# Will this change to a Trainium2 kernel pass its check?

The kernel runs 3 model parts in a row (beit, dsv2, gptneo) on the 8 cores of one Trainium2 chip. It is written with Tile and Bass and kept as a source tree under src/, which a build step joins into one file. The check builds it, runs it in the instruction-level simulator with the race detector on, and compares the outputs with a reference. The source before the change passes.

## The change

~~~diff
--- a/src/beit/finish.py
+++ b/src/beit/finish.py
@@ -1,15 +1,14 @@
 from concourse import mybir
 from src.common.consts import first_column
+from src.common.norms import inv_root
+from src.common.pe import accumulate, turn
 from src.dsv2 import latents
 ALU = mybir.AluOpType
-ACT = mybir.ActivationFunctionType
 SUM = (1, 2, 4, 5)
 def piece(nc, arena, c, t, s, p):
     ls, g = first_column("beit_ls_m"), first_column("dsv2_g_a")
     y, part, ks = arena.bank(SUM[p], 128), (t.yall0, t.yall1, t.yall2, t.yall3)[p], slice(2 * p, 2 * p + 2)
-    for r in range(8):
-        mm = nc.tensor.matmul(y, c.eye[:], part[:, r, :, :], start=r == 0, stop=r == 7)
-    mm.then_inc(s.pe, 1)
+    accumulate(nc, y, ((c.eye[:], part[:, r, :, :]) for r in range(8))).then_inc(s.pe, 1)
     nc.vector.wait_ge(s.pe, p + 1)
     for k in (2 * p, 2 * p + 1):
         last = nc.vector.scalar_tensor_tensor(t.y0T[:, 0, k, :], y[:, (k % 2) * 64:(k % 2 + 1) * 64], c.cols_a[:, ls + k:ls + k + 1],
@@ -42,23 +41,17 @@
     nc.gpsimd.wait_ge(s.dve, 10)
     nc.gpsimd.tensor_copy(t.y0T[:, 1, :, :], t.y0T[:, 0, :, :]).then_inc(s.pool, 1)
     nc.scalar.wait_ge(s.pe, 5)
-    nc.scalar.activation(t.rinv[:], arena.bank(6, 64), ACT.Ln, bias=c.eps6[:], scale=1.0 / 1024).then_inc(s.act, 1)
-    nc.scalar.wait_ge(s.act, 1)
-    nc.scalar.activation(t.rinv[:], t.rinv[:], ACT.Exp, scale=-0.5).then_inc(s.act, 1)
+    inv_root(nc, s, 0, t.rinv[:], arena.bank(6, 64), c.eps6[:], 1.0 / 1024)
     nc.vector.wait_ge(s.act, 2)
     for n, h in enumerate((t.h00, t.h01)):
         nc.vector.tensor_tensor(h[:], t.y0T[:, 0, n * 4:n * 4 + 4, :], t.rinv[:, :].unsqueeze(1).broadcast_to([128, 4, 64]),
                                 ALU.mult).then_inc(s.dve, 1)
     r = d.small[0:64, 0:1]
-    nc.scalar.activation(r, arena.bank(7, 1, rows=64), ACT.Ln, bias=c.eps6[0:64, :], scale=1.0 / 1024).then_inc(s.act, 1)
-    nc.scalar.wait_ge(s.act, 3)
-    nc.scalar.activation(r, r, ACT.Exp, scale=-0.5).then_inc(s.act, 1)
+    inv_root(nc, s, 2, r, arena.bank(7, 1, rows=64), c.eps6[0:64, :], 1.0 / 1024)
     return 7, 4, 14, 1
 def natural(nc, arena, c, t, s):
     tp = arena.bank16(3)
-    for k in range(8):
-        turn = nc.tensor.transpose(tp[0:64, k * 128:(k + 1) * 128], t.y0T[:, 0, k, :], c.eye[:])
-    turn.then_inc(s.pe, 1)
+    turn(nc, tp, (t.y0T[:, 0, k, :] for k in range(8)), c.eye).then_inc(s.pe, 1)
     nc.vector.wait_ge(s.pe, 1)
     nc.vector.tensor_copy(t.y0[:], tp[0:64, :]).then_inc(s.dve, 1)
     return 1, 0, 1, 0
--- a/src/beit/norm_in.py
+++ b/src/beit/norm_in.py
@@ -1,4 +1,5 @@
 from concourse import mybir
+from src.common.norms import inv_root
 from src.common.order import NUMBER
 from src.common.sems import RING
 from src.common.warm import warm
@@ -14,9 +15,7 @@
     nc.vector.wait_ge(s.dve, OF_STATS[i])
     nc.vector.bn_aggr(t.aggr[:, i, :], t.stats[:, i, :, :]).then_inc(s.dve, 1)
     nc.scalar.wait_ge(s.dve, OF_MEAN[i])
-    nc.scalar.activation(rstd, var, ACT.Ln, bias=c.eps6[:]).then_inc(s.act, 1)
-    nc.scalar.wait_ge(s.act, 2 * i + 1)
-    nc.scalar.activation(rstd, rstd, ACT.Exp, scale=-0.5).then_inc(s.act, 1)
+    inv_root(nc, s, 2 * i, rstd, var, c.eps6[:])
 def centre(nc, arena, c, t, s, i):
     nc.vector.wait_ge(s.act, 2 * i + 2)
     nc.vector.tensor_scalar(t.h[:, i, :], t.x[:, i, :], t.aggr[:, i, 0:1], t.small[:, i:i + 1],
--- a/src/beit/out_proj.py
+++ b/src/beit/out_proj.py
@@ -1,7 +1,9 @@
 from concourse import mybir
 from src.beit.config import TILES
 from src.common.consts import first_column
+from src.common.norms import inv_root
 from src.common.order import NUMBER
+from src.common.pe import turn
 from src.common.sems import RING
 ALU = mybir.AluOpType
 ACT = mybir.ActivationFunctionType
@@ -42,17 +44,12 @@
     nc.vector.wait_ge(s.dve, dve + 1)
     nc.vector.scalar_tensor_tensor(var, gap, gap, both[:, 1:2], ALU.mult, ALU.add).then_inc(s.dve, 1)
     nc.scalar.wait_ge(s.dve, dve + 2)
-    nc.scalar.activation(var, var, ACT.Ln, bias=c.eps6[:]).then_inc(s.act, 1)
-    nc.scalar.wait_ge(s.act, act + 1)
-    nc.scalar.activation(var, var, ACT.Exp, scale=-0.5).then_inc(s.act, 1)
+    inv_root(nc, s, act, var, var, c.eps6[:])
     nc.vector.wait_ge(s.act, act + 2)
     nc.vector.tensor_scalar(t.hn[:], t.x1[:], both[:, 0:1], var, ALU.subtract, ALU.mult).then_inc(s.dve, 1)
     nc.tensor.wait_ge(s.dve, dve + 3)
-    for k in range(4):
-        tp = arena.bank16((7, 3)[k // 2])
-        turn = nc.tensor.transpose(tp[:, k % 2 * 128:k % 2 * 128 + 128], t.hn[:, k * 128:(k + 1) * 128], c.eye[:])
-        if k % 2:
-            turn.then_inc(s.pe, 1)
+    for p in range(2):
+        turn(nc, arena.bank16((7, 3)[p]), (t.hn[:, k * 128:(k + 1) * 128] for k in (2 * p, 2 * p + 1)), c.eye).then_inc(s.pe, 1)
     for p, hs in enumerate((t.hs0, t.hs1)):
         tp = arena.bank16((7, 3)[p])
         (nc.scalar, nc.vector)[p].wait_ge(s.pe, pe + 2 + p)
@@ -69,9 +66,7 @@
 def turn_residual(nc, arena, c, t, s, at):
     pe, act, dve, pool = at
     xt = arena.bank(0)
-    for k in range(4):
-        turn = nc.tensor.transpose(xt[:, k * 128:(k + 1) * 128], t.x1[:, k * 128:(k + 1) * 128], c.eye32[:])
-    turn.then_inc(s.pe, 1)
+    turn(nc, xt, (t.x1[:, k * 128:(k + 1) * 128] for k in range(4)), c.eye32).then_inc(s.pe, 1)
     nc.vector.wait_ge(s.pe, pe + 1)
     nc.vector.tensor_tensor(t.x1bT[:].rearrange("p (n k) t -> p k n t", n=2), xt.rearrange("p (k n t) -> p k n t", k=4, n=2),
                             t.bls[:].rearrange("p (n k) -> p k n", n=2).unsqueeze(3).broadcast_to([128, 4, 2, 64]), ALU.add).then_inc(s.dve, 1)
--- a/src/beit/qkv.py
+++ b/src/beit/qkv.py
@@ -3,6 +3,7 @@
 from src.beit.norm_in import ON_ACT
 from src.common.consts import first_column, keep_columns, turn_columns
 from src.common.order import NUMBER
+from src.common.pe import accumulate
 from src.common.sems import RING
 ALU = mybir.AluOpType
 ACT = mybir.ActivationFunctionType
@@ -36,9 +37,7 @@
         nc.tensor.wait_ge(s.ring[load % RING], 16 * (load // RING + 1))
     if r > 3:
         return pe, act
-    for k in range(8):
-        mm = nc.tensor.matmul(arena.bank(5)[:, r * 128:(r + 1) * 128], t.hT[:, k, r * 128:(r + 1) * 128], t.wv[:, k, :],
-                              start=k == 0, stop=k == 7)
+    mm = accumulate(nc, arena.bank(5)[:, r * 128:(r + 1) * 128], ((t.hT[:, k, r * 128:(r + 1) * 128], t.wv[:, k, :]) for k in range(8)))
     if r < 3:
         return pe, act
     mm.then_inc(s.pe, 1)
--- a/src/common/norms.py
+++ b/src/common/norms.py
@@ -1,12 +1,7 @@
 from concourse import mybir
-ALU = mybir.AluOpType
 ACT = mybir.ActivationFunctionType
-def row_stats(nc, stats, aggr, x, width=1024):
-    n = width // 512
-    for i in range(n):
-        nc.vector.bn_stats(stats[:, i, :], x[:, i * 512:(i + 1) * 512])
-    nc.vector.bn_aggr(aggr, stats)
-def inv_sqrt(nc, out, var, eps, scale=1.0):
-    nc.scalar.activation(out, var, ACT.Ln, bias=eps, scale=scale)
-    nc.scalar.activation(out, out, ACT.Exp, scale=-0.5)
+def inv_root(nc, s, act, out, src, eps, scale=1.0):
+    nc.scalar.activation(out, src, ACT.Ln, bias=eps, scale=scale).then_inc(s.act, 1)
+    nc.scalar.wait_ge(s.act, act + 1)
+    nc.scalar.activation(out, out, ACT.Exp, scale=-0.5).then_inc(s.act, 1)
 
--- /dev/null
+++ b/src/common/pe.py
@@ -0,0 +1,17 @@
+def accumulate(nc, out, terms):
+    terms = list(terms)
+    for i, (w, x) in enumerate(terms):
+        mm = nc.tensor.matmul(out, w, x, start=i == 0, stop=i == len(terms) - 1)
+    return mm
+def turn(nc, out, blocks, eye):
+    at = 0
+    for block in blocks:
+        rows = block.shape[0]
+        last = nc.tensor.transpose(out[0:block.shape[1], at:at + rows], block, eye[0:rows, 0:rows])
+        at += rows
+    return last
+def empty(nc, s, on_act, dst, src):
+    if on_act:
+        return nc.scalar.copy(dst, src).then_inc(s.act, 1)
+    return nc.vector.tensor_copy(dst, src).then_inc(s.dve, 1)
+
--- a/src/common/softmax.py
+++ b/src/common/softmax.py
@@ -1,4 +1,5 @@
 from concourse import mybir
+from src.common.pe import turn
 from src.common.warm import warm
 ALU = mybir.AluOpType
 ACT = mybir.ActivationFunctionType
@@ -36,9 +37,7 @@
             if n >= 2:
                 nc.tensor.wait_ge(*evac[n - 2])
             tp = arena.bank16(turned[n % 2])
-            for r in range(w // 128):
-                turn = nc.tensor.transpose(tp[:, r * 128:(r + 1) * 128], pn[:, r * 128:(r + 1) * 128], c.eye[:])
-            turn.then_inc(s.pe, 1)
+            turn(nc, tp, (pn[:, r * 128:(r + 1) * 128] for r in range(w // 128)), c.eye).then_inc(s.pe, 1)
             pe += 1
             of_turn = pe
             if (n + 1) % group == 0 and n + 1 + (ahead - 1) * group < count:
--- a/src/dsv2/down.py
+++ b/src/dsv2/down.py
@@ -1,4 +1,5 @@
 from src.common.order import NUMBER
+from src.common.pe import accumulate, empty, turn
 from src.common.sems import RING
 from src.dsv2.config import HID_TILES, PIECES
 def last_tokens(nc, arena, t, s):
@@ -15,9 +16,7 @@
 def turn_last(nc, arena, c, t, s):
     tp = arena.bank16(5)
     nc.tensor.wait_ge(s.dve, 1)
-    for j in range(4):
-        turn = nc.tensor.transpose(tp[:, j * 128:(j + 1) * 128], t.y16r[:, j * 128:(j + 1) * 128], c.eye[:])
-    turn.then_inc(s.pe, 1)
+    turn(nc, tp, (t.y16r[:, j * 128:(j + 1) * 128] for j in range(4)), c.eye).then_inc(s.pe, 1)
     nc.vector.wait_ge(s.pe, 2)
     nc.vector.tensor_copy(t.y16s[:].rearrange("p (q j) t -> p j q t", q=4),
                           tp[:, 0:512].rearrange("p (j q t) -> p j q t", j=4, q=4)[:, :, :, 16:32]).then_inc(s.dve, 1)
@@ -29,13 +28,11 @@
         out = arena.bank(r % 4, 2 * n)
         for m in range(2):
             at = (2 * r + m) * 128
-            for kk, k in enumerate(HID_TILES):
-                mm = nc.tensor.matmul(out[:, m * n:(m + 1) * n], t.wd[0:k, kk, at:at + 128], t.hid[0:k, kk, first:first + n],
-                                      start=kk == 0, stop=kk == 6)
+            mm = accumulate(nc, out[:, m * n:(m + 1) * n], ((t.wd[0:k, kk, at:at + 128], t.hid[0:k, kk, first:first + n])
+                                                            for kk, k in enumerate(HID_TILES)))
         mm.then_inc(s.pe, 1)
         (nc.vector, nc.scalar)[r % 2].wait_ge(s.pe, i + 1)
-        copy = nc.scalar.copy if r % 2 else nc.vector.tensor_copy
-        copy(ysrc[:, r, :], out).then_inc((s.dve, s.act)[r % 2], 1)
+        empty(nc, s, r % 2 == 1, ysrc[:, r, :], out)
         count[r % 2] += 1
     return len(receivers), count[1], count[0], 0
 
--- a/src/dsv2/experts.py
+++ b/src/dsv2/experts.py
@@ -1,5 +1,7 @@
 from concourse import mybir
+from src.common.norms import inv_root
 from src.common.order import NUMBER
+from src.common.pe import accumulate
 from src.common.sems import RING
 from src.dsv2.config import HID_TILES
 ALU = mybir.AluOpType
@@ -9,17 +11,12 @@
     for part in {0: (f"w{name}0",), 3: (f"w{name}1",), 5: (f"s{name}1",)}.get(j, ()):
         load = NUMBER["dsv2." + part]
         nc.tensor.wait_ge(s.ring[load % RING], 16 * (load // RING + 1))
-    for m, xg in enumerate((t.xg0, t.xg1)):
-        for r in range(8):
-            mm = nc.tensor.matmul(out, w[:, 2 * r + m, j * 128:j * 128 + n], xg[:, r, :], start=m == 0 and r == 0, stop=m == 1 and r == 7)
-    return mm
+    return accumulate(nc, out, ((w[:, 2 * r + m, j * 128:j * 128 + n], xg[:, r, :]) for m, xg in enumerate((t.xg0, t.xg1)) for r in range(8)))
 def inverse_root(nc, arena, c, t, s):
     ss = arena.bank(4, 384)
     nc.tensor.matmul(ss, c.ones32[0:8, :], t.ssall[:], start=True, stop=True).then_inc(s.pe, 1)
     nc.scalar.wait_ge(s.pe, 3)
-    nc.scalar.activation(t.rst[:], ss, ACT.Ln, bias=c.eps6[:], scale=1.0 / 2048).then_inc(s.act, 1)
-    nc.scalar.wait_ge(s.act, 1)
-    nc.scalar.activation(t.rst[:], t.rst[:], ACT.Exp, scale=-0.5).then_inc(s.act, 1)
+    inv_root(nc, s, 0, t.rst[:], ss, c.eps6[:], 1.0 / 2048)
     nc.vector.wait_ge(s.act, 2)
     for i in range(2):
         nc.vector.tensor_tensor(t.rstg[:, i, :], t.rst[:], t.gates[:, i, :], ALU.mult).then_inc(s.dve, 1)
--- a/src/dsv2/finish.py
+++ b/src/dsv2/finish.py
@@ -1,22 +1,18 @@
 from concourse import mybir
+from src.common import pe
 from src.dsv2.config import PIECES
 ALU = mybir.AluOpType
 def add_up(nc, arena, c, t, s, p):
     first, n = PIECES[p]
     y, part = arena.bank(4 + p, 2 * n), (t.yall0, t.yall1)[p]
-    for r in range(8):
-        mm = nc.tensor.matmul(y, c.eye[:], part[:, r, :], start=r == 0, stop=r == 7)
-    mm.then_inc(s.pe, 1)
+    pe.accumulate(nc, y, ((c.eye[:], part[:, r, :]) for r in range(8))).then_inc(s.pe, 1)
     nc.vector.wait_ge(s.pe, 1)
     nc.vector.tensor_tensor((t.y1T0, t.y1T1)[p][:], y.rearrange("p (m c) -> p m c", m=2), t.x2T[:, :, first:first + n], ALU.add).then_inc(s.dve, 1)
     return 1, 0, 1, 0
 def turn(nc, arena, c, t, s, p):
     n, y1T, y1n, tp = PIECES[p][1], (t.y1T0, t.y1T1)[p], (t.y1n0, t.y1n1)[p], arena.bank16(6 + p)
-    for a in range(n // 128):
-        for m in range(2):
-            mm = nc.tensor.transpose(tp[:, a * 256 + m * 128:a * 256 + m * 128 + 128], y1T[:, m, a * 128:(a + 1) * 128], c.eye[:])
-    mm.then_inc(s.pe, 1)
+    pe.turn(nc, tp, (y1T[:, m, a * 128:(a + 1) * 128] for a in range(n // 128) for m in range(2)), c.eye).then_inc(s.pe, 1)
     nc.vector.wait_ge(s.pe, 1)
-    nc.vector.tensor_copy(y1n[:], tp[:, 0:2 * n].rearrange("p (a c) -> p a c", c=256)).then_inc(s.dve, 1)
+    pe.empty(nc, s, False, y1n[:], tp[:, 0:2 * n].rearrange("p (a c) -> p a c", c=256))
     return 1, 0, 1, 0
 
--- a/src/dsv2/latents.py
+++ b/src/dsv2/latents.py
@@ -1,5 +1,6 @@
 from concourse import mybir
 from src.common.consts import first_column
+from src.common.norms import inv_root
 from src.common.order import NUMBER
 from src.common.sems import RING
 ALU = mybir.AluOpType
@@ -23,9 +24,7 @@
     nc.scalar.activation(k512, root, ACT.Square, scale=512.0 ** -0.5).then_inc(s.act, 1)
     nc.scalar.activation(t.latn[:], lat, ACT.Square, accum_out=total).then_inc(s.act, 1)
     nc.scalar.wait_ge(s.act, 2)
-    nc.scalar.activation(total, total, ACT.Ln, bias=c.eps6[0:64, :], scale=k512).then_inc(s.act, 1)
-    nc.scalar.wait_ge(s.act, 3)
-    nc.scalar.activation(total, total, ACT.Exp, scale=-0.5).then_inc(s.act, 1)
+    inv_root(nc, s, 2, total, total, c.eps6[0:64, :], k512)
     nc.vector.scalar_tensor_tensor(t.ktmp[:, 0, :], rot, root, t.kcs[:, 0:64], ALU.mult, ALU.mult)
     nc.vector.scalar_tensor_tensor(t.ktmp[:, 1, 0:32], rot[:, 32:64], root, t.kcs[:, 64:96], ALU.mult, ALU.mult)
     nc.vector.scalar_tensor_tensor(t.ktmp[:, 1, 32:64], rot[:, 0:32], root, t.kcs[:, 96:128], ALU.mult, ALU.mult).then_inc(s.dve, 1)
--- a/src/dsv2/lift.py
+++ b/src/dsv2/lift.py
@@ -1,4 +1,5 @@
 from src.common.order import NUMBER
+from src.common.pe import accumulate, empty
 from src.common.sems import RING
 from src.dsv2.attention import scale_residual
 def run(nc, arena, c, t, s):
@@ -9,21 +10,17 @@
     nc.tensor.wait_ge(s.ring[load % RING], 16 * (load // RING + 1))
     for h in range(2):
         out = arena.bank(3 + h, 384)
-        for k in range(4):
-            mm = nc.tensor.matmul(out, t.lift[:, k, h * 256:h * 256 + 128], t.lat[:, 2:8, k, :], start=k == 0, stop=k == 3)
-        mm.then_inc(s.pe, 1)
+        accumulate(nc, out, ((t.lift[:, k, h * 256:h * 256 + 128], t.lat[:, 2:8, k, :]) for k in range(4))).then_inc(s.pe, 1)
         nc.scalar.wait_ge(s.pe, h + 1)
-        nc.scalar.copy(t.kn[:, h, :], out).then_inc(s.act, 1)
+        empty(nc, s, True, t.kn[:, h, :], out)
     nc.tensor.wait_ge(s.dve, 1)
     for j in range(3):
         out = arena.bank((5, 6, 3)[j], 256)
         if j == 2:
             nc.tensor.wait_ge(s.act, 1)
-        for k in range(4):
-            v = t.lift[:, k, :].rearrange("p (h c) -> p h c", h=2)[:, :, 128:256]
-            mm = nc.tensor.matmul(out, t.latv[:, k, j * 128:(j + 1) * 128], v, start=k == 0, stop=k == 3)
-        mm.then_inc(s.pe, 1)
+        v = t.lift[:].rearrange("p k (h c) -> p k h c", h=2)[:, :, :, 128:256]
+        accumulate(nc, out, ((t.latv[:, k, j * 128:(j + 1) * 128], v[:, k, :, :]) for k in range(4))).then_inc(s.pe, 1)
         nc.vector.wait_ge(s.pe, 3 + j)
-        nc.vector.tensor_copy(t.v[:, j, :], out).then_inc(s.dve, 1)
+        empty(nc, s, False, t.v[:, j, :], out)
     return 5, 2, 4, 0
 
--- a/src/dsv2/weights.py
+++ b/src/dsv2/weights.py
@@ -1,9 +1,9 @@
 from concourse import mybir
 from src.common.consts import first_column
 from src.common.order import NUMBER
+from src.common.pe import empty, turn
 from src.common.sems import RING
 ALU = mybir.AluOpType
-ACT = mybir.ActivationFunctionType
 def diagonals(nc, c, t, s):
     g = first_column("dsv2_g_a")
     for k in range(8):
@@ -23,9 +23,7 @@
         nc.tensor.matmul(out, t.diag[:, k, :], t.wqr[:, k, :], start=True, stop=False)
         nc.tensor.matmul(out, t.diag[:, 8 + k, :], t.wqr[:, 8 + k, :], start=False, stop=True).then_inc(s.pe, 1)
         (nc.scalar, nc.vector)[k % 2].wait_ge(s.pe, k + 1)
-        copy = nc.vector.tensor_copy if k % 2 else nc.scalar.copy
-        copy(t.wqc[:, k, :].rearrange("p (h c) -> p h c", h=2)[:, :, 0:192],
-             out.rearrange("p (h c) -> p h c", h=2)).then_inc((s.act, s.dve)[k % 2], 1)
+        empty(nc, s, k % 2 == 0, t.wqc[:, k, :].rearrange("p (h c) -> p h c", h=2)[:, :, 0:192], out.rearrange("p (h c) -> p h c", h=2))
     w = t.wqc[:, :, :].rearrange("p k (h c) -> p k h c", h=2)
     nc.vector.wait_ge(s.act, 4)
     nc.vector.wait_ge(s.dve, 12)
@@ -43,9 +41,7 @@
     nc.vector.memset(t.gates[64:128, 1, :], 1.0)
     out = arena.bank16(7)
     nc.tensor.wait_ge(s.dve, 1)
-    for i in range(3):
-        turn = nc.tensor.transpose(out[:, i * 128:(i + 1) * 128], t.cs[:, i, :], c.eye[:])
-    turn.then_inc(s.pe, 1)
+    turn(nc, out, (t.cs[:, i, :] for i in range(3)), c.eye).then_inc(s.pe, 1)
     nc.vector.wait_ge(s.pe, 1)
     nc.vector.tensor_scalar(t.qtab[:], out[:, 0:384], scale, None, ALU.mult).then_inc(s.dve, 1)
     return 1, 0, 2, 0
--- a/src/gptneo/norm.py
+++ b/src/gptneo/norm.py
@@ -1,13 +1,12 @@
 from concourse import mybir
 from src.common.consts import first_column
+from src.common.norms import inv_root
+from src.common.pe import accumulate
 ALU = mybir.AluOpType
-ACT = mybir.ActivationFunctionType
 AX = mybir.AxisListType
 def gathered(nc, arena, c, t, d, s):
     x = arena.bank(4, 256)
-    for r in range(8):
-        mm = nc.tensor.matmul(x, c.eye[:], d.y16all[:, r, :], start=r == 0, stop=r == 7)
-    mm.then_inc(s.pe, 1)
+    accumulate(nc, x, ((c.eye[:], d.y16all[:, r, :]) for r in range(8))).then_inc(s.pe, 1)
     nc.vector.wait_ge(s.pe, 1)
     nc.vector.tensor_tensor(t.xT[:].rearrange("p (r m) c -> p r m c", m=2), x.rearrange("p (r m c) -> p r m c", r=8, m=2),
                             d.x2all[:], ALU.add).then_inc(s.dve, 1)
@@ -36,9 +35,7 @@
     var = arena.bank(6, 16)
     nc.tensor.matmul(var, c.ones32[:], t.sums[:, 2, :], start=True, stop=True).then_inc(s.pe, 1)
     nc.scalar.wait_ge(s.pe, 1)
-    nc.scalar.activation(t.sums[:, 3, :], var, ACT.Ln, bias=c.eps5[:], scale=1.0 / 2048).then_inc(s.act, 1)
-    nc.scalar.wait_ge(s.act, 1)
-    nc.scalar.activation(t.sums[:, 3, :], t.sums[:, 3, :], ACT.Exp, scale=-0.5).then_inc(s.act, 1)
+    inv_root(nc, s, 0, t.sums[:, 3, :], var, c.eps5[:], 1.0 / 2048)
     nc.vector.wait_ge(s.act, 2)
     nc.vector.tensor_tensor(t.cen[:], t.cen[:], over_tiles(t.sums[:, 3, :]), ALU.mult).then_inc(s.dve, 1)
     nc.vector.wait_ge(s.dve, 1)
--- a/src/gptneo/qkv.py
+++ b/src/gptneo/qkv.py
@@ -1,5 +1,6 @@
 from concourse import mybir
 from src.common.order import NUMBER
+from src.common.pe import accumulate
 from src.common.sems import RING
 from src.gptneo.config import SCALE
 ALU = mybir.AluOpType
@@ -10,8 +11,7 @@
         nc.tensor.wait_ge(s.ring[load % RING], 16 * (load // RING + 1))
         for h in range(2):
             out = arena.bank(BANKS[i])[:, h * 16:(h + 1) * 16]
-            for k in range(16):
-                mm = nc.tensor.matmul(out, w[:, k, h * 128:(h + 1) * 128], t.hT[:, k, :], start=k == 0, stop=k == 15)
+            mm = accumulate(nc, out, ((w[:, k, h * 128:(h + 1) * 128], t.hT[:, k, :]) for k in range(16)))
         mm.then_inc(s.pe, 1)
     nc.vector.wait_ge(s.pe, 1)
     nc.vector.tensor_scalar(t.qf[:], arena.bank(BANKS[0], 32), SCALE, None, ALU.mult).then_inc(s.dve, 1)
--- a/src/gptneo/weights.py
+++ b/src/gptneo/weights.py
@@ -1,4 +1,5 @@
 from src.common.order import NUMBER
+from src.common.pe import empty, turn
 from src.common.sems import RING
 BANKS = (5, 6)
 def turn_keys(nc, arena, c, t, s, h):
@@ -8,11 +9,8 @@
         if n >= 2:
             nc.tensor.wait_ge((s.dve, s.act)[n % 2], n // 2)
         tp = arena.bank16(BANKS[n % 2])
-        for i in range(4):
-            turn = nc.tensor.transpose(tp[:, i * 128:(i + 1) * 128], t.kp[:, h, 4 * n + i, :], c.eye[:])
-        turn.then_inc(s.pe, 1)
+        turn(nc, tp, (t.kp[:, h, 4 * n + i, :] for i in range(4)), c.eye).then_inc(s.pe, 1)
         (nc.vector, nc.scalar)[n % 2].wait_ge(s.pe, n + 1)
-        copy = nc.scalar.copy if n % 2 else nc.vector.tensor_copy
-        copy(t.kp[:, h, 4 * n:4 * n + 4, :], tp[:, 0:512].rearrange("p (b s) -> p b s", b=4)).then_inc((s.dve, s.act)[n % 2], 1)
+        empty(nc, s, n % 2 == 1, t.kp[:, h, 4 * n:4 * n + 4, :], tp[:, 0:512].rearrange("p (b s) -> p b s", b=4))
     return 4, 2, 2, 0
 
~~~

## Review

The change moves accumulations, transposes, copies and the Ln/Exp pair into helpers of src/common/pe.py and src/common/norms.py; dsv2/finish.py also defines its own turn. This read asks how src/build.py joins the files: does each file keep its own names, and how are imports such as "from src.common import pe" resolved?

~~~text
$ cat -n src/build.py | sed -n '1,80p'
1	"""Joins the modules under src/ into the graded kernel file: python src/build.py [output file].
2	
3	The modules import each other as usual, by full path: "from src.common.arena import place", "from src.common import arena".
4	The walk starts at src/main.py. In the joined file each module's top-level names get the module's path as a prefix, so two
5	modules may use the same name. Not supported: "import *", imports of src modules inside a function, look-ups of a
6	module's names by string (globals(), getattr on a module), assignments to another module's names.
7	"""
8	import ast
9	import json
10	import sys
11	from pathlib import Path
12	
13	SRC = Path(__file__).resolve().parent
14	NAME = (SRC / "NAME").read_text().strip()
15	FUNCS = (ast.FunctionDef, ast.AsyncFunctionDef, ast.Lambda)
16	COMPS = (ast.ListComp, ast.SetComp, ast.DictComp, ast.GeneratorExp)
17	
18	
19	def path_of(module):
20	    return SRC.parent / (module.replace(".", "/") + ".py")
21	
22	
23	def bound(nodes):
24	    """Names that these statements bind in their own scope."""
25	    out, todo = set(), list(nodes)
26	    while todo:
27	        n = todo.pop()
28	        if isinstance(n, (ast.FunctionDef, ast.AsyncFunctionDef, ast.ClassDef)):
29	            out.add(n.name)
30	        elif isinstance(n, (ast.Import, ast.ImportFrom)):
31	            out |= {(a.asname or a.name).split(".")[0] for a in n.names}
32	        elif isinstance(n, COMPS):
33	            todo += [x for x in ast.walk(n) if isinstance(x, ast.NamedExpr)]
34	        elif not isinstance(n, ast.Lambda):
35	            if isinstance(n, ast.Name) and not isinstance(n.ctx, ast.Load):
36	                out.add(n.id)
37	            if isinstance(n, (ast.ExceptHandler, ast.MatchAs, ast.MatchStar)) and n.name:
38	                out.add(n.name)
39	            todo += ast.iter_child_nodes(n)
40	    return out
41	
42	
43	class Module:
44	    def __init__(self, name):
45	        self.name, self.text = name, path_of(name).read_text()
46	        self.tree = ast.parse(self.text, str(path_of(name)))
47	        self.prefix = "" if name == "src.main" else name.removeprefix("src.").replace(".", "_") + "__"
48	        self.names, self.modules, self.drop, self.edits, self.strong, self.futures = {}, {}, [], [], set(), []
49	        for n in ast.walk(self.tree):
50	            ours = isinstance(n, ast.ImportFrom) and (n.level or (n.module or "").split(".")[0] == "src")
51	            ours = ours or isinstance(n, ast.Import) and any(a.name.split(".")[0] == "src" for a in n.names)
52	            if ours and (n not in self.tree.body or getattr(n, "level", 0)):
53	                sys.exit(f"{path_of(name)}:{n.lineno}: import src modules at the top of the file, by full path")
54	            if ours:
55	                self.drop.append(n)
56	                for a in n.names:
57	                    if isinstance(n, ast.Import):
58	                        if not a.asname:
59	                            sys.exit(f"{path_of(name)}:{n.lineno}: write 'import {a.name} as x'")
60	                        self.modules[a.asname] = a.name
61	                    elif path_of(f"{n.module}.{a.name}").exists():
62	                        self.modules[a.asname or a.name] = f"{n.module}.{a.name}"
63	                    else:
64	                        self.names[a.asname or a.name] = (n.module, a.name, n.lineno)
65	            elif isinstance(n, ast.ImportFrom) and n.module == "__future__":
66	                self.drop.append(n)
67	        self.own = bound(n for n in self.tree.body if n not in self.drop)
68	        self.imports = list(dict.fromkeys([m for m, _, _ in self.names.values()] + list(self.modules.values())))
69	
70	    def resolve(self, name, at):
71	        if name in self.own:
72	            return self.name, self.prefix + name
73	        if name not in self.names:
74	            sys.exit(f"{at}: {self.name} has no name {name}")
75	        module, there, line = self.names[name]
76	        return load(module).resolve(there, f"{path_of(self.name)}:{line}")
77	
78	    def edit(self, line, col, old, new):
79	        if new != old:
80	            self.edits.append((line, col, old, new))
~~~

Lines 3 to 6 and 47 show that top-level names of each module other than src.main get the module path as prefix, so two functions called turn may coexist; lines 61 to 64 separate module imports from name imports. This read asks how the walk treats names in function scopes, comprehensions and generator expressions, and attributes of an imported module.

~~~text
$ cat -n src/build.py | sed -n '81,160p'
81	
82	    def visit(self, n, scopes, top):
83	        """scopes: the local names of the enclosing functions; top: whether n runs when the module is loaded."""
84	        local = lambda name: any(name in s for s in scopes)
85	        at = f"{path_of(self.name)}:{getattr(n, 'lineno', 0)}"
86	        if isinstance(n, ast.Attribute) and isinstance(n.value, ast.Name) and n.value.id in self.modules and not local(n.value.id):
87	            assert isinstance(n.ctx, ast.Load) and n.lineno == n.end_lineno, f"{at}: not supported"
88	            home, new = load(self.modules[n.value.id]).resolve(n.attr, at)
89	            self.edits.append((n.lineno, n.col_offset, n.end_col_offset, new))
90	            top and self.strong.add(home)
91	            return
92	        if isinstance(n, ast.Name):
93	            if not local(n.id) and (n.id in self.own or n.id in self.names):
94	                home, new = self.resolve(n.id, at)
95	                self.edit(n.lineno, n.col_offset, n.id, new)
96	                top and self.strong.add(home)
97	            return
98	        if isinstance(n, (ast.Import, ast.ImportFrom)):
99	            if not scopes and self.prefix:
100	                for a in n.names:
101	                    short = (a.asname or a.name).split(".")[0]
102	                    if a.asname or "." not in a.name:
103	                        self.edits.append((a.lineno, a.col_offset, a.end_col_offset, f"{a.name} as {self.prefix}{short}"))
104	                    else:
105	                        self.edits.append((a.lineno, a.col_offset, a.end_col_offset, f"{a.name}, {short} as {self.prefix}{short}"))
106	            return
107	        if isinstance(n, ast.Global):
108	            self.edits.append((n.lineno, n.col_offset, n.end_col_offset, "global " + ", ".join(self.prefix + x for x in n.names)))
109	            return
110	        if isinstance(n, (ast.FunctionDef, ast.AsyncFunctionDef, ast.ClassDef)) and not local(n.name) and n.name in self.own:
111	            line = self.text.split("\n")[n.lineno - 1].encode()
112	            self.edit(n.lineno, line.index(n.name.encode(), line.index(b"class " if isinstance(n, ast.ClassDef) else b"def ", n.col_offset) + 4), n.name, self.prefix + n.name)
113	        if isinstance(n, FUNCS):
114	            a = n.args
115	            args = [*a.posonlyargs, *a.args, *a.kwonlyargs, *filter(None, (a.vararg, a.kwarg))]
116	            outer = [*a.defaults, *filter(None, a.kw_defaults), *getattr(n, "decorator_list", ())]
117	            outer += [x for x in (*(y.annotation for y in args), getattr(n, "returns", None)) if x]
118	            for x in outer:
119	                self.visit(x, scopes, top)
120	            body = n.body if isinstance(n.body, list) else [n.body]
121	            mine = bound(body) | {x.arg for x in args}
122	            mine -= {g for x in ast.walk(n) if isinstance(x, ast.Global) for g in x.names}
123	            inner = [s for s in scopes if not isinstance(s, frozenset)] + [mine]
124	            for x in body:
125	                self.visit(x, inner, False)
126	        elif isinstance(n, ast.ClassDef):
127	            for x in (*n.bases, *n.keywords, *n.decorator_list):
128	                self.visit(x, scopes, top)
129	            for x in n.body:
130	                self.visit(x, [*scopes, frozenset(bound(n.body))], top)
131	        elif isinstance(n, COMPS):
132	            self.visit(n.generators[0].iter, scopes, top)
133	            mine = {x.id for g in n.generators for x in ast.walk(g.target) if isinstance(x, ast.Name)}
134	            inner = [s for s in scopes if not isinstance(s, frozenset)] + [mine]
135	            for x in ast.iter_child_nodes(n):
136	                if x is n.generators[0]:
137	                    for y in (x.target, *x.ifs):
138	                        self.visit(y, inner, top)
139	                else:
140	                    self.visit(x, inner, top)
141	        else:
142	            for x in ast.iter_child_nodes(n):
143	                self.visit(x, scopes, top)
144	
145	    def joined(self):
146	        lines = [x.encode() for x in self.text.rstrip("\n").split("\n")]
147	        for line, col, old, new in sorted(set(self.edits), reverse=True):
148	            end = old if isinstance(old, int) else col + len(old.encode())
149	            lines[line - 1] = lines[line - 1][:col] + new.encode() + lines[line - 1][end:]
150	        for n in self.drop:
151	            lines[n.lineno - 1 : n.end_lineno] = [b""] * (n.end_lineno - n.lineno + 1)
152	        return [x.decode() for x in lines]
153	
154	
155	LOADED = {}
156	
157	
158	def load(name):
159	    if name not in LOADED:
160	        if not path_of(name).exists():
~~~

This grep asks where the names turn, accumulate, empty, row_stats, inv_sqrt and inv_root occur in the source, so that a local name that shadows an imported helper, or a removed function still in use, becomes visible.

~~~text
$ grep -rnE '\b(turn|accumulate|empty|row_stats|inv_sqrt|inv_root)\b|common\.norms|import norms' src
src/gptneo/weights.py:12:            turn = nc.tensor.transpose(tp[:, i * 128:(i + 1) * 128], t.kp[:, h, 4 * n + i, :], c.eye[:])
src/gptneo/weights.py:13:        turn.then_inc(s.pe, 1)
src/common/softmax.py:40:                turn = nc.tensor.transpose(tp[:, r * 128:(r + 1) * 128], pn[:, r * 128:(r + 1) * 128], c.eye[:])
src/common/softmax.py:41:            turn.then_inc(s.pe, 1)
src/common/norms.py:4:def row_stats(nc, stats, aggr, x, width=1024):
src/common/norms.py:9:def inv_sqrt(nc, out, var, eps, scale=1.0):
src/beit/norm_in.py:27:        turn = nc.tensor.transpose(out, t.h[:, i, k:1024:8], c.eye[:])
src/beit/norm_in.py:29:            turn.then_inc(s.pe, 1)
src/beit/finish.py:60:        turn = nc.tensor.transpose(tp[0:64, k * 128:(k + 1) * 128], t.y0T[:, 0, k, :], c.eye[:])
src/beit/finish.py:61:    turn.then_inc(s.pe, 1)
src/beit/out_proj.py:53:        turn = nc.tensor.transpose(tp[:, k % 2 * 128:k % 2 * 128 + 128], t.hn[:, k * 128:(k + 1) * 128], c.eye[:])
src/beit/out_proj.py:55:            turn.then_inc(s.pe, 1)
src/beit/out_proj.py:73:        turn = nc.tensor.transpose(xt[:, k * 128:(k + 1) * 128], t.x1[:, k * 128:(k + 1) * 128], c.eye32[:])
src/beit/out_proj.py:74:    turn.then_inc(s.pe, 1)
src/dsv2/stages.py:22:            at = latents.turn(nc, arena, c, t, s, at)
src/dsv2/stages.py:105:        at = total.turn(nc, arena, k.c, t, s, p)
src/dsv2/down.py:19:        turn = nc.tensor.transpose(tp[:, j * 128:(j + 1) * 128], t.y16r[:, j * 128:(j + 1) * 128], c.eye[:])
src/dsv2/down.py:20:    turn.then_inc(s.pe, 1)
src/dsv2/latents.py:41:def turn(nc, arena, c, t, s, at):
src/dsv2/finish.py:13:def turn(nc, arena, c, t, s, p):
src/dsv2/weights.py:47:        turn = nc.tensor.transpose(out[:, i * 128:(i + 1) * 128], t.cs[:, i, :], c.eye[:])
src/dsv2/weights.py:48:    turn.then_inc(s.pe, 1)
~~~

The grep showed no caller of row_stats or inv_sqrt in src, and the local names turn sit on lines the change removes, apart from src/beit/norm_in.py lines 27 and 29, in a file that does not import the helper turn. This grep asks where ACT is still used, since ACT is dropped from beit/finish.py, gptneo/norm.py and dsv2/weights.py.

~~~text
$ grep -rnE '\bACT\b' src
src/gptneo/norm.py:4:ACT = mybir.ActivationFunctionType
src/gptneo/norm.py:39:    nc.scalar.activation(t.sums[:, 3, :], var, ACT.Ln, bias=c.eps5[:], scale=1.0 / 2048).then_inc(s.act, 1)
src/gptneo/norm.py:41:    nc.scalar.activation(t.sums[:, 3, :], t.sums[:, 3, :], ACT.Exp, scale=-0.5).then_inc(s.act, 1)
src/gptneo/attention.py:5:ACT = mybir.ActivationFunctionType
src/gptneo/attention.py:31:    nc.scalar.activation(m[:, 4:5], new, ACT.Exp, bias=m[:, 2:3])
src/gptneo/attention.py:32:    nc.scalar.activation(t.p[:], sc, ACT.Exp, bias=m[:, 2:3], accum_out=m[:, 3:4]).then_inc(s.act, 1)
src/common/softmax.py:4:ACT = mybir.ActivationFunctionType
src/common/softmax.py:25:            nc.scalar.activation(pn, sb, ACT.Exp, bias=m[:, k:k + 1], scale=1.0, accum_out=m[:, k + 1:k + 2]).then_inc(s.act, 1)
src/common/norms.py:3:ACT = mybir.ActivationFunctionType
src/common/norms.py:10:    nc.scalar.activation(out, var, ACT.Ln, bias=eps, scale=scale)
src/common/norms.py:11:    nc.scalar.activation(out, out, ACT.Exp, scale=-0.5)
src/beit/norm_in.py:6:ACT = mybir.ActivationFunctionType
src/beit/norm_in.py:17:    nc.scalar.activation(rstd, var, ACT.Ln, bias=c.eps6[:]).then_inc(s.act, 1)
src/beit/norm_in.py:19:    nc.scalar.activation(rstd, rstd, ACT.Exp, scale=-0.5).then_inc(s.act, 1)
src/beit/norm_in.py:44:            nc.scalar.activation(t.hT[:, k, :], src, ACT.Identity, bias=bias, scale=gain).then_inc(s.act, 1)
src/beit/mlp.py:6:ACT = mybir.ActivationFunctionType
src/beit/mlp.py:22:        nc.scalar.activation(t.hid[:, m, :], arena.bank(UP[m]), ACT.Gelu_apprx_tanh, bias=c.cols_a[:, b + m:b + m + 1],
src/beit/finish.py:5:ACT = mybir.ActivationFunctionType
src/beit/finish.py:45:    nc.scalar.activation(t.rinv[:], arena.bank(6, 64), ACT.Ln, bias=c.eps6[:], scale=1.0 / 1024).then_inc(s.act, 1)
src/beit/finish.py:47:    nc.scalar.activation(t.rinv[:], t.rinv[:], ACT.Exp, scale=-0.5).then_inc(s.act, 1)
src/beit/finish.py:53:    nc.scalar.activation(r, arena.bank(7, 1, rows=64), ACT.Ln, bias=c.eps6[0:64, :], scale=1.0 / 1024).then_inc(s.act, 1)
src/beit/finish.py:55:    nc.scalar.activation(r, r, ACT.Exp, scale=-0.5).then_inc(s.act, 1)
src/beit/attention.py:7:ACT = mybir.ActivationFunctionType
src/beit/attention.py:27:        nc.scalar.activation(t.mixT[:], arena.bank(4), ACT.Identity, bias=c.cols_a[:, bv:bv + 1], scale=1.0).then_inc(s.act, 1)
src/beit/out_proj.py:7:ACT = mybir.ActivationFunctionType
src/beit/out_proj.py:45:    nc.scalar.activation(var, var, ACT.Ln, bias=c.eps6[:]).then_inc(s.act, 1)
src/beit/out_proj.py:47:    nc.scalar.activation(var, var, ACT.Exp, scale=-0.5).then_inc(s.act, 1)
src/beit/out_proj.py:66:                last = nc.scalar.activation(hs[:, i, :], src, ACT.Identity, bias=bias, scale=gain)
src/beit/qkv.py:8:ACT = mybir.ActivationFunctionType
src/beit/qkv.py:31:    nc.scalar.activation(t.kT[:], arena.bank(5), ACT.Identity, bias=c.cols_a[:, bk:bk + 1], scale=1.0).then_inc(s.act, 1)
src/dsv2/experts.py:6:ACT = mybir.ActivationFunctionType
src/dsv2/experts.py:20:    nc.scalar.activation(t.rst[:], ss, ACT.Ln, bias=c.eps6[:], scale=1.0 / 2048).then_inc(s.act, 1)
src/dsv2/experts.py:22:    nc.scalar.activation(t.rst[:], t.rst[:], ACT.Exp, scale=-0.5).then_inc(s.act, 1)
src/dsv2/experts.py:45:        nc.scalar.activation(sil, t1, ACT.Silu).then_inc(s.act, 1)
src/dsv2/latents.py:6:ACT = mybir.ActivationFunctionType
src/dsv2/latents.py:23:    nc.scalar.activation(k512, root, ACT.Square, scale=512.0 ** -0.5).then_inc(s.act, 1)
src/dsv2/latents.py:24:    nc.scalar.activation(t.latn[:], lat, ACT.Square, accum_out=total).then_inc(s.act, 1)
src/dsv2/latents.py:26:    nc.scalar.activation(total, total, ACT.Ln, bias=c.eps6[0:64, :], scale=k512).then_inc(s.act, 1)
src/dsv2/latents.py:28:    nc.scalar.activation(total, total, ACT.Exp, scale=-0.5).then_inc(s.act, 1)
src/dsv2/weights.py:6:ACT = mybir.ActivationFunctionType
~~~

ACT in beit/finish.py, gptneo/norm.py and dsv2/weights.py is used on lines the change removes or is defined without use. Hazards that stay: block.shape[0] below 128 would shift later column offsets in turn; HID_TILES not of length 7 would move stop; the eye slices; the lift view. This grep asks where y0T, hn, x1, kp, cs, y16r, eye and HID_TILES get their shapes.

~~~text
$ grep -rnE '\b(y0T|hn|x1|kp|cs|y16r|y1T0|y1T1|eye|eye32|lift|latv|HID_TILES|PIECES|TILES|pn)\b.*(\[[0-9]|=|\()|"(y0T|hn|x1|kp|cs|y16r|y1T0|eye|eye32|lift)"' src
src/gptneo/stages.py:10:        settle(done, s, at, [t.kp, c.eye, arena.banks[5], arena.banks[6]])
src/gptneo/stages.py:16:        settle(done, s, at, [k.d.y16all, k.d.x2all, t.xT, t.sums, k.c.eye, k.arena.banks[4]])
src/gptneo/stages.py:43:        settle(done, s, at, [t.qb, t.prod, t.kp, t.sT, t.small, t.p, t.diag, c.eye32, c.ones32, *[arena.banks[i] for i in (4, 6, 7)]])
src/gptneo/stages.py:49:        settle(done, s, at, [t.vn, t.vp, t.p, t.diag, t.pT, t.mix, c.eye, c.ones32, *[arena.banks[i] for i in (4, 5, 7)]])
src/gptneo/stages.py:56:        settle(done, s, at, [t.mixall, t.wo, t.xr, t.bo, t.o, k.c.eye, arena.banks[5]])
src/gptneo/norm.py:9:        mm = nc.tensor.matmul(x, c.eye[:], d.y16all[:, r, :], start=r == 0, stop=r == 7)
src/gptneo/plan.py:3:    "gptneo.kp": ("raw", 0, [128, 2, 16, 128], BF16),
src/gptneo/attention.py:12:        mm = nc.tensor.matmul(sT[:, n:n + 1], t.kp[:, n // 16, n % 16, :], t.qb[:, n:n + 1], start=True, stop=True)
src/gptneo/attention.py:19:    nc.tensor.transpose(sc, t.sT[:], c.eye32[:]).then_inc(s.pe, 1)
src/gptneo/attention.py:41:    nc.vector.tensor_scalar(t.diag[:], c.eye32[0:32, 0:32], m[:, 7:8], None, ALU.mult).then_inc(s.dve, 1)
src/gptneo/attention.py:47:    nc.tensor.transpose(tp, t.p[:], c.eye[0:32, 0:32]).then_inc(s.pe, 1)
src/gptneo/weights.py:16:        copy(t.kp[:, h, 4 * n:4 * n + 4, :], tp[:, 0:512].rearrange("p (b s) -> p b s", b=4)).then_inc((s.dve, s.act)[n % 2], 1)
src/gptneo/out_proj.py:16:            nc.tensor.matmul(out[:, m * 128:(m + 1) * 128], t.xr[:, m, :], c.eye[:], start=False, stop=False)
src/gptneo/loads.py:6:        for name, w, key in (("k", t.kp, "gptneo_k_past"), ("v", t.vp, "gptneo_v_past")):
src/common/warm.py:3:        nc.tensor.matmul(arena.bank(bank), c.ones[:], c.eye[:].unsqueeze(1).broadcast_to([128, 4, 128]), start=True, stop=True)
src/common/consts.py:6:    "const.eye": ("const", 0, [P, P], BF16),
src/common/consts.py:10:    "const.eye32": ("const", 1024, [P, P], F32),
src/common/consts.py:38:    g.affine_select(c.eye[:], c.ones[:], [[-1, P]], ALU.is_equal, 0.0, base=0, channel_multiplier=1)
src/common/consts.py:40:    g.affine_select(c.eye32[:], c.ones32[:], [[-1, P]], ALU.is_equal, 0.0, base=0, channel_multiplier=1)
src/common/consts.py:61:    nc.tensor.transpose(arena.bank16(bank)[:, 0:n], rows[0:n, :], c.eye[0:n, 0:n]).then_inc(s.pe, 1)
src/common/softmax.py:20:            sb, pn, k = arena.bank(ring[(n + 1) % len(ring)], widths[n + 1]), p[:, (n + 1) % 3, 0:widths[n + 1]], 4 * n + 4
src/common/softmax.py:25:            nc.scalar.activation(pn, sb, ACT.Exp, bias=m[:, k:k + 1], scale=1.0, accum_out=m[:, k + 1:k + 2]).then_inc(s.act, 1)
src/common/softmax.py:29:            pn, k, w = p[:, n % 3, 0:widths[n]], 4 * n, widths[n]
src/common/softmax.py:33:            nc.vector.tensor_scalar(pn, pn, m[:, k + 2:k + 3], None, ALU.mult).then_inc(s.dve, 1)
src/common/softmax.py:40:                turn = nc.tensor.transpose(tp[:, r * 128:(r + 1) * 128], pn[:, r * 128:(r + 1) * 128], c.eye[:])
src/beit/stages.py:92:        settle(done, s, at, [t.y0T, t.y0, k.c.eye, k.arena.banks[3]])
src/beit/config.py:8:TILES = (0, 1, 4, 5), (2, 3, 6, 7)
src/beit/mlp.py:12:    for i, k in enumerate(TILES[0]):
src/beit/mlp.py:18:        for i, k in enumerate(TILES[1]):
src/beit/plan.py:19:    "beit.x1": ("down", 16384, [128, 512], F32),
src/beit/plan.py:20:    "beit.hn": ("down", 18432, [128, 512], BF16),
src/beit/plan.py:40:    "beit.y0T": ("act", 11264, [128, 2, 8, 64], BF16),
src/beit/finish.py:11:        mm = nc.tensor.matmul(y, c.eye[:], part[:, r, :, :], start=r == 0, stop=r == 7)
src/beit/finish.py:15:        last = nc.vector.scalar_tensor_tensor(t.y0T[:, 0, k, :], y[:, (k % 2) * 64:(k % 2 + 1) * 64], c.cols_a[:, ls + k:ls + k + 1],
src/beit/finish.py:43:    nc.gpsimd.tensor_copy(t.y0T[:, 1, :, :], t.y0T[:, 0, :, :]).then_inc(s.pool, 1)
src/beit/finish.py:50:        nc.vector.tensor_tensor(h[:], t.y0T[:, 0, n * 4:n * 4 + 4, :], t.rinv[:, :].unsqueeze(1).broadcast_to([128, 4, 64]),
src/beit/out_proj.py:26:    nc.vector.tensor_tensor(t.x1[:], arena.bank(5), t.lsa[:], ALU.mult).then_inc(s.dve, 1)
src/beit/out_proj.py:28:    nc.vector.tensor_tensor(t.x1[:], t.x1[:], t.xres[:], ALU.add).then_inc(s.dve, 1)
src/beit/out_proj.py:30:    nc.vector.bn_stats(t.stats[:, 0, 0, :], t.x1[:]).then_inc(s.dve, 1)
src/beit/out_proj.py:49:    nc.vector.tensor_scalar(t.hn[:], t.x1[:], both[:, 0:1], var, ALU.subtract, ALU.mult).then_inc(s.dve, 1)
(72 lines in all)
~~~

The grep showed kp, x1, hn and y0T with 128 partitions and eye and eye32 as square P by P tiles. The dsv2 shapes were cut off. This line count lists the files under src, to ask which files hold the tile placements that the call sites depend on.

~~~text
$ wc -l src/*
    1 src/NAME
   33 src/beit/attention.py
    9 src/beit/config.py
   64 src/beit/finish.py
   22 src/beit/loads.py
   41 src/beit/mlp.py
   48 src/beit/norm_in.py
   78 src/beit/out_proj.py
   52 src/beit/plan.py
   47 src/beit/qkv.py
   96 src/beit/stages.py
  206 src/build.py
   36 src/common/arena.py
   65 src/common/consts.py
   10 src/common/exchange.py
   11 src/common/norms.py
   12 src/common/order.py
   12 src/common/sems.py
   83 src/common/softmax.py
   10 src/common/stream.py
    3 src/common/warm.py
   31 src/dsv2/attention.py
   10 src/dsv2/config.py
   40 src/dsv2/down.py
   51 src/dsv2/experts.py
   21 src/dsv2/finish.py
   53 src/dsv2/latents.py
   28 src/dsv2/lift.py
   30 src/dsv2/loads.py
   31 src/dsv2/out_proj.py
   65 src/dsv2/plan.py
   22 src/dsv2/query.py
  109 src/dsv2/stages.py
   12 src/dsv2/start.py
   51 src/dsv2/weights.py
   60 src/gptneo/attention.py
    4 src/gptneo/config.py
   11 src/gptneo/loads.py
   46 src/gptneo/norm.py
   22 src/gptneo/out_proj.py
   29 src/gptneo/plan.py
   24 src/gptneo/qkv.py
   59 src/gptneo/stages.py
   17 src/gptneo/weights.py
    6 src/main.py
   57 src/schedule.py
   13 src/shards.py
 1841 total
~~~

This read of src/dsv2/plan.py asks for shapes of cs, y16r, y1T, lift, latv, hid, xg and rst.

~~~text
$ cat -n src/dsv2/plan.py | sed -n '1,65p'
1	from src.common.arena import BF16, F32
2	TABLE = {
3	    "dsv2.wqr": ("raw", 0, [128, 16, 384], BF16),
4	    "dsv2.wkvr": ("raw", 12288, [128, 16, 576], BF16),
5	    "dsv2.wqc": ("attn", 0, [128, 8, 512], BF16),
6	    "dsv2.lift": ("attn", 17408, [128, 4, 512], BF16),
7	    "dsv2.wo": ("attn", 21504, [128, 16, 256], BF16),
8	    "dsv2.wg": ("gate", 0, [128, 16, 880], BF16),
9	    "dsv2.wu": ("up", 0, [128, 16, 880], BF16),
10	    "dsv2.wd": ("down", 0, [128, 7, 2048], BF16),
11	    "dsv2.diag": ("act", 2048, [128, 16, 128], BF16),
12	    "dsv2.qtab": ("const", 3200, [128, 384], F32),
13	    "dsv2.cs": ("const", 4736, [128, 3, 128], BF16),
14	    "dsv2.kcs": ("const", 5504, [64, 128], BF16),
15	    "dsv2.gates": ("const", 5760, [128, 2, 384], BF16),
16	    "dsv2.lsrc": ("const", 7296, [128, 5, 64], BF16),
17	    "dsv2.latn": ("const", 7936, [64, 512], BF16),
18	    "dsv2.krot": ("const", 8960, [64, 2, 64], BF16),
19	    "dsv2.ktmp": ("const", 9216, [64, 2, 64], F32),
20	    "dsv2.small": ("const", 9728, [128, 64], F32),
21	    "dsv2.hT0": ("early", 0, [128, 8, 4, 64], BF16),
22	    "dsv2.hT1": ("early", 4096, [128, 8, 4, 64], BF16),
23	    "dsv2.lat": ("early", 8192, [128, 8, 5, 64], BF16),
24	    "dsv2.mix0": ("early", 13312, [128, 8, 384], BF16),
25	    "dsv2.mix1": ("early", 19456, [128, 8, 384], BF16),
26	    "dsv2.resid": ("early", 25600, [128, 8, 2, 64], BF16),
27	    "dsv2.qn": ("early", 27648, [128, 2, 384], BF16),
28	    "dsv2.qr": ("early", 29184, [128, 2, 384], BF16),
29	    "dsv2.kn": ("early", 30720, [128, 2, 384], BF16),
30	    "dsv2.v": ("early", 32256, [128, 3, 256], BF16),
31	    "dsv2.pt": ("early", 33792, [128, 2, 3, 384], BF16),
32	    "dsv2.p": ("early", 38400, [128, 3, 384], BF16),
33	    "dsv2.latv": ("act", 2048, [128, 4, 384], BF16),
34	    "dsv2.mixs0": ("act", 5120, [128, 384], BF16),
35	    "dsv2.mixs1": ("act", 5888, [128, 384], BF16),
36	    "dsv2.x2T": ("raw", 24576, [128, 2, 384], F32),
37	    "dsv2.residg": ("act", 6656, [128, 2, 384], BF16),
38	    "dsv2.xgs0": ("act", 8192, [128, 384], BF16),
39	    "dsv2.xgs1": ("act", 8960, [128, 384], BF16),
40	    "dsv2.sq": ("act", 9728, [128, 2, 384], BF16),
41	    "dsv2.ssrow": ("act", 11264, [1, 384], F32),
42	    "dsv2.xg0": ("early", 0, [128, 8, 384], BF16),
43	    "dsv2.xg1": ("early", 6144, [128, 8, 384], BF16),
44	    "dsv2.x2all": ("early", 12288, [128, 8, 2, 16], F32),
45	    "dsv2.ssall": ("early", 40960, [8, 384], F32),
46	    "dsv2.rst": ("early", 27648, [128, 384], F32),
47	    "dsv2.rstg": ("early", 29184, [128, 2, 384], F32),
48	    "dsv2.t1": ("early", 32256, [128, 2, 384], F32),
49	    "dsv2.t2": ("early", 35328, [128, 2, 384], F32),
50	    "dsv2.sil": ("early", 38400, [128, 2, 384], BF16),
51	    "dsv2.hid": ("act", 0, [128, 7, 384], BF16),
52	    "dsv2.ysrc0": ("early", 13312, [128, 8, 512], BF16),
53	    "dsv2.ysrc1": ("early", 21504, [128, 8, 256], BF16),
54	    "dsv2.yall0": ("gate", 0, [128, 8, 512], BF16),
55	    "dsv2.yall1": ("gate", 8192, [128, 8, 256], BF16),
56	    "dsv2.y16all": ("gate", 12288, [128, 8, 256], BF16),
57	    "dsv2.y1all0": ("up", 0, [128, 2, 8, 256], BF16),
58	    "dsv2.y1all1": ("up", 8192, [128, 1, 8, 256], BF16),
59	    "dsv2.y16r": ("gate", 20992, [128, 512], BF16),
60	    "dsv2.y16s": ("gate", 22016, [128, 16, 16], BF16),
61	    "dsv2.y1T0": ("gate", 25088, [128, 2, 256], BF16),
62	    "dsv2.y1T1": ("gate", 26112, [128, 2, 128], BF16),
63	    "dsv2.y1n0": ("gate", 26624, [128, 2, 256], BF16),
64	    "dsv2.y1n1": ("gate", 27648, [128, 1, 256], BF16),
65	}
~~~

The earlier results left HID_TILES and PIECES unseen. This read asks whether HID_TILES has seven entries, so that stop falls on kk 6 as before, and whether PIECES widths divide by 128.

~~~text
$ cat -n src/dsv2/config.py | sed -n '1,10p'
1	TOKENS, WIDTH = 384, 2048
2	HEADS, NOPE, ROT, LATENT = 2, 128, 64, 512
3	SCALE = 0.093819419
4	EXPERT, SHARED = 704, 176
5	HID = EXPERT + SHARED
6	HID_TILES = [128] * 6 + [112]
7	SPLIT = 384
8	KT = WIDTH // 128
9	PIECES = ((0, 256), (256, 128))
10	FIRST = 2
~~~

HID_TILES has six entries of 128 and one of 112, so stop stays on kk 6; PIECES widths are 256 and 128; in plan.py cs, y16r, y1T0, y1T1 and p have 128 partitions. The finish file of beit is changed at four call sites. This read asks which act counts stand before each Ln/Exp pair, which waits surround them, and whether the parameter names s and d exist in the functions that call the helpers.

~~~text
$ cat -n src/beit/finish.py | sed -n '1,64p'
1	from concourse import mybir
2	from src.common.consts import first_column
3	from src.dsv2 import latents
4	ALU = mybir.AluOpType
5	ACT = mybir.ActivationFunctionType
6	SUM = (1, 2, 4, 5)
7	def piece(nc, arena, c, t, s, p):
8	    ls, g = first_column("beit_ls_m"), first_column("dsv2_g_a")
9	    y, part, ks = arena.bank(SUM[p], 128), (t.yall0, t.yall1, t.yall2, t.yall3)[p], slice(2 * p, 2 * p + 2)
10	    for r in range(8):
11	        mm = nc.tensor.matmul(y, c.eye[:], part[:, r, :, :], start=r == 0, stop=r == 7)
12	    mm.then_inc(s.pe, 1)
13	    nc.vector.wait_ge(s.pe, p + 1)
14	    for k in (2 * p, 2 * p + 1):
15	        last = nc.vector.scalar_tensor_tensor(t.y0T[:, 0, k, :], y[:, (k % 2) * 64:(k % 2 + 1) * 64], c.cols_a[:, ls + k:ls + k + 1],
16	                                              t.x1bT[:, k, :], ALU.mult, ALU.add)
17	    last.then_inc(s.dve, 1)
18	    nc.vector.wait_ge(s.dve, 3 * p + 1)
19	    own = t.y0T[:, 0, ks, :]
20	    nc.vector.tensor_tensor(t.sq[:, ks, :], own, own, ALU.mult).then_inc(s.dve, 1)
21	    for half in range(2):
22	        gains = c.cols_b[:, g + 8 * half + 2 * p:g + 8 * half + 2 * p + 2].unsqueeze(2).broadcast_to([128, 2, 64])
23	        last = nc.vector.tensor_tensor(t.y0g[:, half, ks, :], own, gains, ALU.mult)
24	    last.then_inc(s.dve, 1)
25	def squares(nc, arena, c, t, s, p):
26	    nc.tensor.wait_ge(s.dve, 3 * p + 2)
27	    for k in (2 * p, 2 * p + 1):
28	        row = nc.tensor.matmul(arena.bank(6, 64), c.ones[:], t.sq[:, k, :], start=k == 0, stop=k == 7)
29	        col = nc.tensor.matmul(arena.bank(7, 1, rows=64), t.sq[:, k, :], c.ones[:, 0:1], start=k == 0, stop=k == 7)
30	    return col
31	def run(nc, arena, c, t, d, s):
32	    for p in range(4):
33	        piece(nc, arena, c, t, s, p)
34	        if p:
35	            squares(nc, arena, c, t, s, p - 1)
36	        if p in (1, 2):
37	            latents.project(nc, arena, t, d, s, p - 1)
38	    squares(nc, arena, c, t, s, 3).then_inc(s.pe, 1)
39	    latents.project(nc, arena, t, d, s, 2)
40	    for last in latents.project(nc, arena, t, d, s, 3):
41	        last.then_inc(s.pe, 1)
42	    nc.gpsimd.wait_ge(s.dve, 10)
43	    nc.gpsimd.tensor_copy(t.y0T[:, 1, :, :], t.y0T[:, 0, :, :]).then_inc(s.pool, 1)
44	    nc.scalar.wait_ge(s.pe, 5)
45	    nc.scalar.activation(t.rinv[:], arena.bank(6, 64), ACT.Ln, bias=c.eps6[:], scale=1.0 / 1024).then_inc(s.act, 1)
46	    nc.scalar.wait_ge(s.act, 1)
47	    nc.scalar.activation(t.rinv[:], t.rinv[:], ACT.Exp, scale=-0.5).then_inc(s.act, 1)
48	    nc.vector.wait_ge(s.act, 2)
49	    for n, h in enumerate((t.h00, t.h01)):
50	        nc.vector.tensor_tensor(h[:], t.y0T[:, 0, n * 4:n * 4 + 4, :], t.rinv[:, :].unsqueeze(1).broadcast_to([128, 4, 64]),
51	                                ALU.mult).then_inc(s.dve, 1)
52	    r = d.small[0:64, 0:1]
53	    nc.scalar.activation(r, arena.bank(7, 1, rows=64), ACT.Ln, bias=c.eps6[0:64, :], scale=1.0 / 1024).then_inc(s.act, 1)
54	    nc.scalar.wait_ge(s.act, 3)
55	    nc.scalar.activation(r, r, ACT.Exp, scale=-0.5).then_inc(s.act, 1)
56	    return 7, 4, 14, 1
57	def natural(nc, arena, c, t, s):
58	    tp = arena.bank16(3)
59	    for k in range(8):
60	        turn = nc.tensor.transpose(tp[0:64, k * 128:(k + 1) * 128], t.y0T[:, 0, k, :], c.eye[:])
61	    turn.then_inc(s.pe, 1)
62	    nc.vector.wait_ge(s.pe, 1)
63	    nc.vector.tensor_copy(t.y0[:], tp[0:64, :]).then_inc(s.dve, 1)
64	    return 1, 0, 1, 0
~~~

The earlier results did not show the lift file. This read of src/dsv2/lift.py asks which waits guard the lift, latv, kn and v accesses, and what engine and semaphore the two copies use before the change.

~~~text
$ cat -n src/dsv2/lift.py | sed -n '1,28p'
1	from src.common.order import NUMBER
2	from src.common.sems import RING
3	from src.dsv2.attention import scale_residual
4	def run(nc, arena, c, t, s):
5	    scale_residual(nc, c, t, s)
6	    nc.vector.tensor_copy(t.latv[:].rearrange("p k (r c) -> p k r c", r=6),
7	                          t.lat[:, 2:8, 0:4, :].rearrange("p r k c -> p k r c")).then_inc(s.dve, 1)
8	    load = NUMBER["dsv2.lift"]
9	    nc.tensor.wait_ge(s.ring[load % RING], 16 * (load // RING + 1))
10	    for h in range(2):
11	        out = arena.bank(3 + h, 384)
12	        for k in range(4):
13	            mm = nc.tensor.matmul(out, t.lift[:, k, h * 256:h * 256 + 128], t.lat[:, 2:8, k, :], start=k == 0, stop=k == 3)
14	        mm.then_inc(s.pe, 1)
15	        nc.scalar.wait_ge(s.pe, h + 1)
16	        nc.scalar.copy(t.kn[:, h, :], out).then_inc(s.act, 1)
17	    nc.tensor.wait_ge(s.dve, 1)
18	    for j in range(3):
19	        out = arena.bank((5, 6, 3)[j], 256)
20	        if j == 2:
21	            nc.tensor.wait_ge(s.act, 1)
22	        for k in range(4):
23	            v = t.lift[:, k, :].rearrange("p (h c) -> p h c", h=2)[:, :, 128:256]
24	            mm = nc.tensor.matmul(out, t.latv[:, k, j * 128:(j + 1) * 128], v, start=k == 0, stop=k == 3)
25	        mm.then_inc(s.pe, 1)
26	        nc.vector.wait_ge(s.pe, 3 + j)
27	        nc.vector.tensor_copy(t.v[:, j, :], out).then_inc(s.dve, 1)
28	    return 5, 2, 4, 0
~~~

The earlier grep showed Ln and Exp in src/dsv2/latents.py lines 26 and 28. This read asks how many act increments precede the pair and what the scale argument k512 is.

~~~text
$ cat -n src/dsv2/latents.py | sed -n '1,53p'
1	from concourse import mybir
2	from src.common.consts import first_column
3	from src.common.order import NUMBER
4	from src.common.sems import RING
5	ALU = mybir.AluOpType
6	ACT = mybir.ActivationFunctionType
7	def project(nc, arena, b, t, s, p):
8	    for part in (p // 2 * 2, p // 2 * 2 + 1) if p % 2 == 0 else ():
9	        load = NUMBER[f"dsv2.wkvr{part}"]
10	        nc.tensor.wait_ge(s.ring[load % RING], 16 * (load // RING + 1))
11	    nc.tensor.wait_ge(s.dve, 3 * p + 3)
12	    last = []
13	    for out, cols in ((arena.bank(0, rows=64), slice(0, 512)), (arena.bank(3, 64, rows=64), slice(512, 576))):
14	        for k in (2 * p, 2 * p + 1):
15	            for half in range(2):
16	                mm = nc.tensor.matmul(out, b.y0g[:, half, k, :], t.wkvr[:, 8 * half + k, cols],
17	                                      start=k == 0 and half == 0, stop=k == 7 and half == 1)
18	        last.append(mm)
19	    return last
20	def norm(nc, arena, c, t, s):
21	    lat, rot = arena.bank(0, rows=64), arena.bank(3, 64, rows=64)
22	    root, total, k512, scale = (t.small[0:64, i:i + 1] for i in range(4))
23	    nc.scalar.activation(k512, root, ACT.Square, scale=512.0 ** -0.5).then_inc(s.act, 1)
24	    nc.scalar.activation(t.latn[:], lat, ACT.Square, accum_out=total).then_inc(s.act, 1)
25	    nc.scalar.wait_ge(s.act, 2)
26	    nc.scalar.activation(total, total, ACT.Ln, bias=c.eps6[0:64, :], scale=k512).then_inc(s.act, 1)
27	    nc.scalar.wait_ge(s.act, 3)
28	    nc.scalar.activation(total, total, ACT.Exp, scale=-0.5).then_inc(s.act, 1)
29	    nc.vector.scalar_tensor_tensor(t.ktmp[:, 0, :], rot, root, t.kcs[:, 0:64], ALU.mult, ALU.mult)
30	    nc.vector.scalar_tensor_tensor(t.ktmp[:, 1, 0:32], rot[:, 32:64], root, t.kcs[:, 64:96], ALU.mult, ALU.mult)
31	    nc.vector.scalar_tensor_tensor(t.ktmp[:, 1, 32:64], rot[:, 0:32], root, t.kcs[:, 96:128], ALU.mult, ALU.mult).then_inc(s.dve, 1)
32	    nc.vector.wait_ge(s.dve, 1)
33	    for d in range(2):
34	        add = nc.vector.tensor_tensor(t.krot[:, d, :], t.ktmp[:, 0, :], t.ktmp[:, 1, :], ALU.add)
35	    add.then_inc(s.dve, 1)
36	    nc.vector.wait_ge(s.act, 4)
37	    nc.vector.tensor_tensor(scale, root, total, ALU.mult).then_inc(s.dve, 1)
38	    nc.vector.wait_ge(s.dve, 3)
39	    nc.vector.tensor_scalar(t.latn[:], lat, scale, None, ALU.mult).then_inc(s.dve, 1)
40	    return 0, 4, 4, 0
41	def turn(nc, arena, c, t, s, at):
42	    pe, act, dve, pool = at
43	    g = first_column("dsv2_g_c")
44	    tp = arena.bank16(5)
45	    nc.tensor.wait_ge(s.dve, dve)
46	    for k in range(4):
47	        nc.tensor.transpose(tp[:, k * 64:(k + 1) * 64], t.latn[:, k * 128:(k + 1) * 128], c.eye[0:64, 0:64])
48	    nc.tensor.transpose(tp[:, 256:320], t.krot[:, :, :].rearrange("p d c -> p (d c)"), c.eye[0:64, 0:64]).then_inc(s.pe, 1)
49	    nc.vector.wait_ge(s.pe, pe + 1)
50	    nc.vector.tensor_tensor(t.lsrc[:, 0:4, :], tp[:, 0:256].rearrange("p (k t) -> p k t", k=4),
51	                            c.cols_b[:, g:g + 4].unsqueeze(2).broadcast_to([128, 4, 64]), ALU.mult)
52	    nc.vector.tensor_copy(t.lsrc[:, 4, :], tp[:, 256:320]).then_inc(s.dve, 1)
53	    return pe + 1, act, dve + 1, pool
~~~

The earlier results showed two transposes per column pair in src/dsv2/finish.py only through the change. This read asks for the complete present offsets and imports there, to compare with running offsets.

~~~text
$ cat -n src/dsv2/finish.py | sed -n '1,21p'
1	from concourse import mybir
2	from src.dsv2.config import PIECES
3	ALU = mybir.AluOpType
4	def add_up(nc, arena, c, t, s, p):
5	    first, n = PIECES[p]
6	    y, part = arena.bank(4 + p, 2 * n), (t.yall0, t.yall1)[p]
7	    for r in range(8):
8	        mm = nc.tensor.matmul(y, c.eye[:], part[:, r, :], start=r == 0, stop=r == 7)
9	    mm.then_inc(s.pe, 1)
10	    nc.vector.wait_ge(s.pe, 1)
11	    nc.vector.tensor_tensor((t.y1T0, t.y1T1)[p][:], y.rearrange("p (m c) -> p m c", m=2), t.x2T[:, :, first:first + n], ALU.add).then_inc(s.dve, 1)
12	    return 1, 0, 1, 0
13	def turn(nc, arena, c, t, s, p):
14	    n, y1T, y1n, tp = PIECES[p][1], (t.y1T0, t.y1T1)[p], (t.y1n0, t.y1n1)[p], arena.bank16(6 + p)
15	    for a in range(n // 128):
16	        for m in range(2):
17	            mm = nc.tensor.transpose(tp[:, a * 256 + m * 128:a * 256 + m * 128 + 128], y1T[:, m, a * 128:(a + 1) * 128], c.eye[:])
18	    mm.then_inc(s.pe, 1)
19	    nc.vector.wait_ge(s.pe, 1)
20	    nc.vector.tensor_copy(y1n[:], tp[:, 0:2 * n].rearrange("p (a c) -> p a c", c=256)).then_inc(s.dve, 1)
21	    return 1, 0, 1, 0
~~~

y1T has 128 rows, matching running offsets a*256+m*128. Every hazard named earlier meets lines that keep order and bytes as before. The remaining question is whether the changed kernel's run agrees.

## Verdict

1. The change moves matmul chains, transposes, copies and Ln/Exp pairs into helpers; the waits around the calls stay in place.
2. Names: src/build.py lines 47, 61-64 and 86-96 prefix names per module, so pe.turn and dsv2/finish.py's turn coexist. A grep over src/ showed no use of row_stats or inv_sqrt outside norms.py, and no ACT use is left in the three files that drop it.
3. Counts: inv_root waits for act + 1. Bases 0 and 2 (beit/finish.py 46, 54), 2 (latents.py 27), and, in the diff, 2*i (norm_in.py), act (out_proj.py) and 0 (experts.py, gptneo/norm.py) give the old counts.
4. Offsets (weighs most): turn advances by block.shape[0]. y0T, x1, hn, kp, cs, y16r, y1T and the dsv2 p tile have 128 partitions in the plans, so columns are unchanged; y1T order gives 0, 128, 256, 384, equal to a*256+m*128. y0T blocks have 64 columns, hence rows 0:64 as before.
5. Start/stop: HID_TILES has 7 entries, so stop stays at kk 6; experts.py keeps m outer, r inner, 16 terms.
6. Engines: empty takes scalar for odd r in down.py, even k in dsv2/weights.py and odd n in gptneo/weights.py, as before.
7. lift.py's view selects columns 128:256 of each 256, the same bytes. No hazard stays open in the lines read.

Forecast: passes.

## The check

~~~text
tile_stack_beit_dsv2_gptneo.py: 46 modules, 1655 lines
Relative error of output 0 in the simulator: 3.509e-03
Relative error of output 1 in the simulator: 5.953e-03
Relative error of output 2 in the simulator: 6.323e-03
1 passed
~~~

## What the pass rests on

The run answers the question: the changed kernel passed, with relative errors of 3.509e-03, 5.953e-03 and 6.323e-03. The helper inv_root holds one wait for act + 1 between Ln and Exp at its call sites. This grep in docs asks whether a second instruction on one engine may read the result of the first without a semaphore.

~~~text
$ grep -rnE 'same engine|same-engine|pipelin|in.order|RAW|RaceCondition|race detector' docs
(library or docs, not printed)
~~~

The run showed a pass and nothing of the race rules. This grep in lib/concourse asks how the race detector treats two accesses by one engine, so that the effect of a missing wait in inv_root can be judged.

~~~text
$ grep -rnE '[Ss]ame.engine.*(race|order|hazard|sem|wait)|RaceCondition|detect_race|race_detect' lib/concourse
(library or docs, not printed)
~~~

This grep in docs/trainium-docs/engines asks what the engine pages say on such a read by the scalar engine.

~~~text
$ grep -rnE 'ACT.*(read-after-write|RAW|unwaited|race)|[Ss]calar.*(read-after-write|race|unwaited)|nc\.scalar.*wait_ge|back-to-back.*(ACT|Activation)' docs/trainium-docs/engines
(library or docs, not printed)
~~~

This run takes only the wait on s.act out of inv_root and asks whether the race detector then reports Ln and Exp on the same bytes as unordered.

In inv_root of src/common/norms.py the scalar engine writes out with Ln and then reads and writes it with Exp. The wait for s.act at act + 1 orders the Exp after the finished Ln; being on one engine likely does not suffice. Without it, the first call in the run, likely statistics of src/beit/norm_in.py on a column of t.small, leaves the pair unordered and the race detector should report RaceCondition. The final count of s.act stays the same, so no wait should hang.

~~~diff
--- a/src/common/norms.py
+++ b/src/common/norms.py
@@ -2,6 +2,5 @@
 ACT = mybir.ActivationFunctionType
 def inv_root(nc, s, act, out, src, eps, scale=1.0):
     nc.scalar.activation(out, src, ACT.Ln, bias=eps, scale=scale).then_inc(s.act, 1)
-    nc.scalar.wait_ge(s.act, act + 1)
     nc.scalar.activation(out, out, ACT.Exp, scale=-0.5).then_inc(s.act, 1)
 
~~~

Data race: the build should pass, then the race detector should raise RaceCondition in the simulator between the Ln and the Exp of inv_root, likely first on beit's small tile from src/beit/norm_in.py.

~~~text
tile_stack_beit_dsv2_gptneo.py: 46 modules, 1654 lines
E   concourse.bass_interp.WorkerRaceCondition: Worker process crashed during simulation: 1 (exit code 1), 2 (exit code 1), 3 (exit code 1), 4 (exit code 1), 5 (exit code 1), 6 (exit code 1), 7 (exit code 1), 8 (exit code 1)
E   Worker 1 raised bass_rust.RaceCondition: Single-core race (core 0)
E   READ(timed_kernel/beit.small_154) without proper synchronization with prior op WRITE(timed_kernel/beit.small_154) which is Activation instruction #16, but this READ is only synchronized with Activation instructions through #0.
E   Prior Instruction I-380 : ACT Activation wait:S[Pool_88]>=7 out=[dt.float32@timed_kernel/beit.small_154_set:[[64, 128], [1, 1]]] in=[dt.float32@timed_kernel/beit.aggr_153_set+1:[[8, 128], [1, 1]], dt.float32@timed_kernel/const.eps6_106_set:[[1, 128], [1, 1]], 1, 0] func=ActivationFunctionType.Ln  update:S[act]++1 layer=timed_kernel
E   Current Instruction I-381 : ACT Activation out=[dt.float32@timed_kernel/beit.small_154_set:[[64, 128], [1, 1]]] in=[dt.float32@timed_kernel/beit.small_154_set:[[64, 128], [1, 1]], 0, -0.5, 0] func=ActivationFunctionType.Exp  update:S[act]++1 layer=timed_kernel
E   Prior WRITE AP: PhysicalAccessPattern(ap=[[64, 128], [1, 1]], offset=0, dtype=dt.float32, dynamic_ap_info=None, memref='timed_kernel/beit.small_154', memsetref='timed_kernel/beit.small_154_set', shape_register=None, bass_ap=None)
E   Current READ AP: PhysicalAccessPattern(ap=[[64, 128], [1, 1]], offset=0, dtype=dt.float32, dynamic_ap_info=None, memref='timed_kernel/beit.small_154', memsetref='timed_kernel/beit.small_154_set', shape_register=None, bass_ap=None)
E   Shadow view of prior WRITE:53
E   Shadow view of current READ:53
E   Prior Instruction Traceback:
E     File "test_sim_stack_beit_dsv2_gptneo.py", line 1161, in test_tile_stack_beit_dsv2_gptneo
E       _rtest()
E     File "test_sim_stack_beit_dsv2_gptneo.py", line 867, in test_tile_stack_beit_dsv2_gptneo
E       _ret = tile_stack_beit_dsv2_gptneo_kernel(tc, ins, outs)
E     File "src/main.py:6, in tile_stack_beit_dsv2_gptneo_kernel
E       schedule__run(tc, ins, outs)
E     File "src/schedule.py:29, in schedule__run
E       beit_stages__attention(k)
E     File "src/beit/stages.py:37, in beit_stages__attention
E       at = beit_norm_in__run(nc, arena, c, t, s)
E     File "src/beit/norm_in.py:30, in beit_norm_in__run
E       beit_norm_in__statistics(nc, c, t, s, 0)
E     File "src/beit/norm_in.py:18, in beit_norm_in__statistics
E       common_norms__inv_root(nc, s, 2 * i, rstd, var, c.eps6[:])
E     File "src/common/norms.py:4, in common_norms__inv_root
E       nc.scalar.activation(out, src, common_norms__ACT.Ln, bias=eps, scale=scale).then_inc(s.act, 1)
E   Current Instruction Traceback:
E     File "test_sim_stack_beit_dsv2_gptneo.py", line 1161, in test_tile_stack_beit_dsv2_gptneo
E       _rtest()
E     File "test_sim_stack_beit_dsv2_gptneo.py", line 867, in test_tile_stack_beit_dsv2_gptneo
E       _ret = tile_stack_beit_dsv2_gptneo_kernel(tc, ins, outs)
E     File "src/main.py:6, in tile_stack_beit_dsv2_gptneo_kernel
E       schedule__run(tc, ins, outs)
E     File "src/schedule.py:29, in schedule__run
E       beit_stages__attention(k)
E     File "src/beit/stages.py:37, in beit_stages__attention
E       at = beit_norm_in__run(nc, arena, c, t, s)
E     File "src/beit/norm_in.py:30, in beit_norm_in__run
E       beit_norm_in__statistics(nc, c, t, s, 0)
E     File "src/beit/norm_in.py:18, in beit_norm_in__statistics
...
E     File "src/common/norms.py:5, in common_norms__inv_root
E       nc.scalar.activation(out, out, common_norms__ACT.Exp, scale=-0.5).then_inc(s.act, 1)
E   caused by RuntimeError: in instruction I-381: OpDebugInfo(OpDebugInfoData { op_name: None, tensorizer_id: None, filename: Some("tile_stack_beit_dsv2_gptneo.py"), lineno: Some(73), bass_funcname: Some("common_norms__inv_root"), kernel_name: Some("test_tile_stack_beit_dsv2_gptneo:timed_kernel"), 
E   (The other workers' errors are in this exception's `raised`, and on stderr.)
1 failed
~~~

## Why

The change passes with the Ln/Exp pair moved into inv_root of src/common/norms.py, where the scalar engine still waits for s.act at act + 1 between the two; in src/beit/norm_in.py the base 2 * i gives the count that stood there before. Taking out only that wait gave RaceCondition: worker 1 reported the Exp's read of beit.small as not synchronized with the Ln's write to it, in the call of statistics with i = 0. That run does not isolate the other inv_root call sites, and no run isolates accumulate, turn or empty; the pass covers them only together. In these runs, Ln followed by Exp on beit.small, both on the scalar engine, held with the s.act wait between them and failed as a data race without it.

Read before the verdict: src/build.py:1-80, src/build.py:81-160, src/dsv2/plan.py:1-65, src/dsv2/config.py:1-10, src/beit/finish.py:1-64, src/dsv2/lift.py:1-28, src/dsv2/latents.py:1-53, src/dsv2/finish.py:1-21.
